# Will this change to a Trainium2 kernel pass its check?

The kernel runs 3 model parts in a row (sdxl, openelm, qwen317) on the 8 cores of one Trainium2 chip. It is written with Tile and Bass and kept as a source tree under src/, which a build step joins into one file. The check builds it, runs it in the instruction-level simulator with the race detector on, and compares the outputs with a reference. The source before the change passes.

## The change

~~~diff
--- a/src/common/arena.py
+++ b/src/common/arena.py
@@ -14,6 +14,18 @@
         self.bytes = -(-size // 32) * 32
     def meets(self, other):
         return self.first <= other.last and other.first <= self.last
+class Use:
+    def __init__(self, name, buffer, shape, first, last, at=0):
+        self.name, self.buffer, self.shape, self.first, self.last, self.at, self.size = name, buffer, shape, first, last, at, 1
+        for n in shape:
+            self.size *= n
+    def view(self, tile):
+        dims = "abcd"[: len(self.shape)]
+        sizes = dict(zip(dims, self.shape))
+        return tile[:, self.at : self.at + self.size].rearrange(f"p ({' '.join(dims)}) -> p {' '.join(dims)}", **sizes)
+    def meets(self, other):
+        apart = self.at >= other.at + other.size or other.at >= self.at + self.size
+        return self.buffer == other.buffer and not apart and self.first <= other.last and other.first <= self.last
 WEIGHTS = [(1, 1), (1, 0.5), (0.5, 0.5), (2, 1), (1, 2), (0, 1), (1, 0), (0.25, 0.5), (0.5, 1)]
 def pack(regions, capacity=SBUF_BYTES):
     for n, (a, b) in enumerate(WEIGHTS):
@@ -37,11 +49,14 @@
         placed.append(r)
     return {r.name: r for r in regions}
 class Arena:
-    def __init__(self, sbuf, psum, regions):
+    def __init__(self, sbuf, psum, regions, uses):
         self.sbuf, self.psum, self.regions, self.now, self.serial = sbuf, psum, pack(regions), 0, 0
-        self.banks, self.turn = {}, {}
+        self.banks, self.turn, self.uses = {}, {}, {u.name: u for u in uses}
+        for u in uses:
+            for other in uses:
+                assert u is other or not u.meets(other), f"{u.name} and {other.name} meet in {u.buffer}"
     def check(self, name):
-        r = self.regions[name]
+        r = self.uses[name] if name in self.uses else self.regions[name]
         assert r.first <= self.now <= r.last, f"{name} is planned for {ORDER[r.first]} to {ORDER[r.last]}, not {ORDER[self.now]}"
     def tile(self, name):
         r = self.regions[name]
--- a/src/common/core.py
+++ b/src/common/core.py
@@ -12,9 +12,15 @@
         self.tiles = {}
     def tile(self, name):
         self.arena.check(name)
+        use = self.arena.uses.get(name)
+        if use:
+            return use.view(self.tile(use.buffer))
         if name not in self.tiles:
             self.tiles[name] = self.arena.tile(name)
         return self.tiles[name]
+    def whole(self, name):
+        self.arena.check(name)
+        return self.tile(self.arena.uses[name].buffer if name in self.arena.uses else name)
     def bank(self, group, shape, dtype=F32):
         return self.arena.bank(group, shape, dtype)
     def find_index(self):
--- a/src/common/exchange.py
+++ b/src/common/exchange.py
@@ -2,12 +2,14 @@
 from concourse.replica_groups import get_cc_xor_peer_info
 from src.common.core import CORES
 GROUPS = [list(range(CORES))]
+PIECES = {"s_op_all": 2, "s_part_all1": 2, "s_part_all0": 2, "q_part_all": 2}
 class Exchange:
     def __init__(self, k):
         self.k, self.block, self.cc, self.sems, self.flying, self.sent, self.arrivals = k, None, None, {}, [], {}, []
-    def open(self, names, sends):
-        self.close()
-        tiles = [self.k.tile(n) for n in names if ":" not in n]
+    def open(self, sends):
+        uses = self.k.arena.uses.values()
+        names = [f"{u.name}:{n}" if n else u.name for u in uses for n in range(PIECES.get(u.name, 1))]
+        tiles = [self.k.tile(n) for n in dict.fromkeys(u.buffer for u in uses)]
         self.block = self.k.tc.collective(replica_groups=GROUPS, shared_outs=[t[:] for t in tiles], sems=len(names) + sends)
         self.cc = self.block.__enter__()
         self.sems, self.local = dict(zip(names, self.cc.sems)), list(self.cc.sems[len(names) :])
@@ -20,10 +22,9 @@
         waits, self.arrivals = self.arrivals, []
         return [self.sent.get(local, arrival) for local, arrival in waits], [arrival for _, arrival in waits]
     def close(self):
-        if self.block is not None:
-            self.settle()
-            self.block.__exit__(None, None, None)
-            self.block = None
+        self.settle()
+        assert not self.local, f"{len(self.local)} sends less than planned"
+        self.block.__exit__(None, None, None)
     def _broadcast(self, name, src, dst, critical, **form):
         dst, local = self.k.tile(name)[:] if dst is None else dst, self.local.pop()
         inc = self.cc.remote_dma_broadcast_einops(dst, src, remote_sem=self.sems[name], local_sem=local, **form)
--- a/src/openelm/attn.py
+++ b/src/openelm/attn.py
@@ -54,6 +54,5 @@
         hT = k.tile(f"o_h2T{half}")
         k.copy("va"[half], hT[:].rearrange("p (m j) q -> p m j q", m=3), src[:, :, :, half, :])
         k.exchange.gather(f"o_h2T_all{half}", hT[:].rearrange("p n q -> p (n q)"), "R p c -> S p R c", critical=half == 0)
-    k.exchange.settle()
     nc.scalar.copy(k.tile("o_x1")[:], out[:])
 
--- a/src/openelm/ffn.py
+++ b/src/openelm/ffn.py
@@ -12,7 +12,7 @@
     return first, ([part[:, j, :] for j in range(4)], lambda mt: hid[:, mt, :], down, 4, cfg.PIECE)
 def critical(k, half, banks):
     first, second = parts(k, half)
-    reads = [k.tile(n) for n in (f"o_h2T_all{half}", f"o_hid{half}", *(f"o_w{n}{j}" for n in ("gate", "up", "down") for j in range(2)))]
+    reads = [k.whole(n) for n in (f"o_h2T_all{half}", f"o_hid{half}", *(f"o_w{n}{j}" for n in ("gate", "up", "down") for j in range(2)))]
     pipeline.mlp(k, banks, reads, first[0], first[7], [(first, [(k.tile(f"o_part{half}"), second)])])
     send_parts(k, half)
 def background(k, half, banks):
--- a/src/openelm/plan.py
+++ b/src/openelm/plan.py
@@ -1,5 +1,5 @@
 from src.common.core import BF16, F32
-from src.sdxl.plan import region
+from src.sdxl.plan import region, use
 SMALL = [
     region("o_cs_in", [64], BF16, "start", "s_oproj"),
     region("o_cs32", [64], F32, "s_ckv", "s_oproj"),
@@ -16,7 +16,8 @@
     *[region(f"o_wq{n}", [2, 3, 768], BF16, "s_ln3", "o_qkv", "s_ffn1") for n in range(2)],
     region("o_wkv", [2, 4, 3, 192], BF16, "s_ln3", "o_qkv", "s_ffn1"),
     *[region(f"o_wo{n}", [2, 1536], BF16, ("s_ln3", "s_red1")[n // 2], "o_wo", ("s_ffn1", "s_red1")[n // 2]) for n in range(3)],
-    *[region(f"o_w{n}{c}", [2, 3, 448], BF16, "s_red1", "q_ffn", load) for n, load in (("gate", None), ("up", "o_attn")) for c in range(2)],
+    *[region(f"o_wgate{c}", [2, 3, 448], BF16, "s_red1", "q_ffn") for c in range(2)],
+    *[region(f"o_wup{c}", [2, 3, 448], BF16, "o_kv", "q_ffn", "o_attn") for c in range(2)],
     *[region(f"o_wdown{n}", [2, 1536], BF16, "o_in", "q_ffn", ("o_attn", "o_ffn0")[n]) for n in range(2)],
 ]
 WORK = [
@@ -30,7 +31,6 @@
     region("o_qkv", [5, 64], BF16, "o_qkv", "o_kv"),
     region("o_QT", [12, 32], BF16, "o_kv", "o_attn"),
     region("o_kvT", [128], BF16, "o_kv", "o_wo"),
-    region("o_kvT_all", [8, 96], BF16, "s_oproj", "o_attn"),
     region("o_V", [2, 3, 65], BF16, "o_in", "o_attn"),
     region("o_vT", [3, 256], BF16, "o_attn", "o_attn"),
     *[region(f"o_p{n}", [256], BF16, "o_attn", "o_attn") for n in range(3)],
@@ -41,16 +41,21 @@
     region("o_h2", [384], BF16, "o_wo", "o_wo"),
     *[region(f"o_h2T{half}", [12, 16], BF16, "o_wo", "o_red0") for half in range(2)],
     region("o_x1", [384], F32, "o_wo", "q_ffn"),
-    *[region(f"o_h2T_all{half}", [8, 192], BF16, "s_oproj", ("o_ffn0", "q_ffn")[half]) for half in range(2)],
     *[region(f"o_act{n}", [128], BF16, "o_ffn0", "q_ffn") for n in range(4)],
     region("o_hid0", [4, 128], BF16, "o_ffn0", "o_ffn0"),
     region("o_hid1", [4, 128], BF16, "o_ffn0", "q_ffn"),
     region("o_part0", [4, 384], BF16, "o_ffn0", "o_red0"),
     region("o_part1", [4, 384], BF16, "o_ffn0", "q_out"),
-    *[region(f"o_part_all{h}", [8, 384], BF16, "o_ffn0", "q_ffn") for h in range(2)],
     region("o_y0", [384], BF16, "o_red0", "q_out"),
     region("o_y1", [384], BF16, "q_ffn", "end"),
-    *[region(f"o_y_all{h}", [8, 384], BF16, "o_ffn0", "end") for h in range(2)],
 ]
 REGIONS = SMALL + WEIGHTS + WORK
+USES = [
+    use("o_kvT_all", "x_d", [8, 96], "s_red1", "o_attn"),
+    *[use(f"o_h2T_all{half}", "x_e", [8, 192], "s_red1", ("o_ffn0", "q_in")[half], 1536 * half) for half in range(2)],
+    use("o_part_all0", "x_a", [8, 384], "o_in", "o_red0"),
+    use("o_part_all1", "x_d", [8, 384], "o_wo", "q_ffn"),
+    use("o_y_all0", "x_b", [8, 384], "q_in", "end"),
+    use("o_y_all1", "x_e", [8, 384], "q_ffn", "end"),
+]
 
--- a/src/qwen317/ffn.py
+++ b/src/qwen317/ffn.py
@@ -10,7 +10,7 @@
     hT, hid = k.tile("q_hT_all"), k.tile("q_hid")
     rhs = lambda n: hT[:, :, 16 * n : 16 * n + 16]
     acts = [k.tile(f"q_act{n}") for n in range(6)]
-    reads = [hT, hid, *(k.tile(f"q_w{n}{j}") for n in ("gate", "up", "down") for j in range(6))]
+    reads = [k.whole("q_hT_all"), hid, *(k.tile(f"q_w{n}{j}") for n in ("gate", "up", "down") for j in range(6))]
     first = (hid, P, cfg.KT, rhs, lambda i, n, cols: weight(k, i, n, cols), cfg.MTS, ACT.Silu, acts)
     parts = []
     for n in range(2):
--- a/src/qwen317/plan.py
+++ b/src/qwen317/plan.py
@@ -1,5 +1,5 @@
 from src.common.core import BF16, F32
-from src.sdxl.plan import region
+from src.sdxl.plan import region, use
 START = {"gate": ["o_attn"] + ["o_ffn0"] * 5, "up": ["o_ffn0"] * 3 + ["q_in"] * 3}
 LOAD = {("gate", j): ["o_ffn0", "q_in", "q_ffn"][j // 2] for j in range(6)} | {("up", j): "q_ffn" for j in range(6)}
 REGIONS = [
@@ -11,13 +11,15 @@
     region("q_rms_sq", [384], BF16, "q_in", "q_in"),
     region("q_h", [384], BF16, "q_in", "q_in"),
     region("q_hT", [16, 16], BF16, "q_in", "q_ffn"),
-    region("q_hT_all", [8, 256], BF16, "o_ffn0", "q_ffn"),
     region("q_place", [4, 128], BF16, "s_ckv", "q_ffn"),
     *[region(f"q_act{n}", [128], BF16, "q_ffn", "q_ffn") for n in range(6)],
     region("q_hid", [6, 128], BF16, "q_ffn", "q_ffn"),
     *[region(f"q_part{n}", [2, 512], BF16, "q_ffn", "end") for n in range(2)],
-    region("q_part_all", [8, 256], BF16, "q_in", "q_out"),
     region("q_y", [256], BF16, "q_out", "end"),
-    region("q_y_all", [8, 256], BF16, "o_ffn0", "end"),
+]
+USES = [
+    use("q_hT_all", "x_c", [8, 256], "o_ffn0", "q_ffn"),
+    use("q_part_all", "x_a", [8, 256], "q_in", "q_out"),
+    use("q_y_all", "x_c", [8, 256], "q_out", "end"),
 ]
 
--- a/src/schedule.py
+++ b/src/schedule.py
@@ -18,7 +18,7 @@
 from src.qwen317 import plan as q_plan
 from src.sdxl import ckv, crossattn, ffn, ln1, load, oproj, qkv, selfattn
 from src.sdxl import config as cfg
-from src.sdxl.plan import REGIONS
+from src.sdxl.plan import REGIONS, USES
 LOADS = [
     "s_wk", "s_wv", "s_wq", "s_mem", "s_wckv", "s_wo",
     *[f"s_w{n}{j}{part}" for n in ("cq", "co") for part in range(2) for j in range(2)],
@@ -26,7 +26,6 @@
     "o_wq0", "o_wq1", "o_wkv", "o_wo0", "o_wo1", "o_wo2", *[f"o_w{n}{c}" for n in ("gate", "up", "down") for c in range(2)],
     *[f"q_wgate{j}" for j in range(6)], *[f"q_wup{j}" for j in range(6)], *[f"q_wdown{m}" for m in range(6)],
 ]
-LAST = ["o_y_all0", "o_y_all1", "q_y_all"]
 def at(k, stage):
     k.arena.now = AT[stage]
     k.stream.pump()
@@ -40,7 +39,7 @@
     consts.early(k, cfg.EPS)
     qkv.prepare(k)
     load.pad(k)
-    k.exchange.open(["s_kv_peer", "s_op_all", "s_op_all:1", "s_ckv_all"], sends=4)
+    k.exchange.open(sends=19)
     consts.moves(k)
     consts.sums(k)
     small = vectors.load(k) + load.own_rows(k)
@@ -67,8 +66,7 @@
     warm(k, 8)
     resume(k, "s_oproj")
     oproj.self_out(k, x1)
-    h3T, h2T = ["s_h3T_all10", "s_h3T_all11", "s_h3T_all0"], ["o_h2T_all0", "o_h2T_all1"]
-    k.exchange.open([*h3T, "s_part_all1", "s_part_all1:1", "o_kvT_all", *h2T, "s_y_all1", "s_part_all0", "s_part_all0:1"], sends=10)
+    k.exchange.settle()
     at(k, "s_cq")
     crossattn.queries(k)
     at(k, "s_cattn")
@@ -105,12 +103,13 @@
     at(k, "o_wo")
     o_attn.project(k)
     k.filler.drain()
+    k.nc.gpsimd.memset(k.tile("s_y_all0")[0:1, 0, 0:1], 0.0)
     ffn.send_parts(k, 0)
+    k.exchange.settle(2)
     warm(k, 14)
     resume(k, "o_ffn0")
-    k.exchange.open(["o_part_all0", "q_hT_all", "o_part_all1", "s_y_all0"], sends=3)
     o_ffn.critical(k, 0, "mm")
-    k.exchange.settle()
+    k.exchange.settle(3)
     k.stream.gate(k.exchange.gates())
     ffn.reduce(k, 0, ffn.begin(k, 0, "wide"))
     ffn.send_out(k, 0)
@@ -125,7 +124,6 @@
     k.stream.gate(k.exchange.gates())
     k.filler.drain()
     o_ffn.send_parts(k, 1)
-    k.exchange.open(["q_part_all", "q_part_all:1", *LAST], sends=2)
 def qwen(k):
     at(k, "q_ffn")
     k.arena.set_banks(tr=(0, 1), mm=(2, 3, 6, 7), bg=(4, 5), wide=(0, 1), warm=(4,))
@@ -147,7 +145,7 @@
 def run_all(tc, ins, outs):
     k = Core(tc, ins, outs)
     with tc.sbuf_pool(name="arena", bufs=1) as sbuf, tc.psum_pool(name="banks", bufs=1) as psum, tc.manual_schedule():
-        k.arena = Arena(sbuf, psum, REGIONS + o_plan.REGIONS + q_plan.REGIONS)
+        k.arena = Arena(sbuf, psum, REGIONS + o_plan.REGIONS + q_plan.REGIONS, USES + o_plan.USES + q_plan.USES)
         loads = {**load.weights(k), **o_load.weights(k), **q_load.weights(k)}
         k.stream = Stream(k, [(name, loads[name]) for name in LOADS])
         k.exchange, k.filler, k.sems = Exchange(k), Filler(), Sems(k)
--- a/src/sdxl/ffn.py
+++ b/src/sdxl/ffn.py
@@ -33,9 +33,9 @@
     rhs = lambda c, mt: k.tile(f"s_wdown{mt // 3}")[:, mt % 3, c * 320 : (c + 1) * 320]
     return [part[:, j, :] for j in range(4)], lhs, rhs, cfg.HT, cfg.QUARTER
 def critical(k, banks):
-    names = ["s_h3T_all10", "s_h3T_all11", "s_hid1", *(f"s_w{n}{j}" for n in ("gate", "up", "down") for j in range(2))]
+    names = ["s_h3T_all10", "s_hid1", *(f"s_w{n}{j}" for n in ("gate", "up", "down") for j in range(2))]
     steps = [(hidden(k, 1, half), [(k.tile(f"s_part1{half}"), down(k, 1, half))]) for half in range(2)]
-    pipeline.mlp(k, banks, [k.tile(n) for n in names], k.tile("s_hid1"), [k.tile(f"s_act{n}") for n in range(5)], steps)
+    pipeline.mlp(k, banks, [k.whole(n) for n in dict.fromkeys(names)], k.tile("s_hid1"), [k.tile(f"s_act{n}") for n in range(5)], steps)
     send_parts(k, 1)
     k.exchange.settle()
 def send_parts(k, par):
--- a/src/sdxl/plan.py
+++ b/src/sdxl/plan.py
@@ -1,8 +1,10 @@
-from src.common.arena import Region
+from src.common.arena import Region, Use
 from src.common.core import BF16, F32, P
 from src.common.stages import AT
 def region(name, shape, dtype, first, last, load=None):
     return Region(name, [P, *shape], dtype, AT[first], AT[last], load and AT[load])
+def use(name, buffer, shape, first, last, at=0):
+    return Use(name, buffer, shape, AT[first], AT[last], at)
 CONSTANTS = [
     region("ident", [128], BF16, "start", "end"),
     region("zeros", [512], BF16, "start", "end"),
@@ -45,7 +47,6 @@
     region("s_hT", [10, 256], BF16, "s_ln1", "s_qkv"),
     region("s_QT", [3, 256], BF16, "s_qkv", "s_attn"),
     region("s_kv", [1418], BF16, "start", "s_attn"),
-    region("s_kv_peer", [1418], BF16, "start", "s_attn"),
     *[region(f"s_P{n}", [512], BF16, "s_attn", "s_attn") for n in range(4)],
     *[region(f"s_PT{n}", [4, 128], BF16, "s_attn", "s_attn") for n in range(4)],
     region("s_nmax", [10], F32, "s_attn", "s_attn"),
@@ -53,11 +54,9 @@
     region("s_mix", [2, 320], BF16, "s_attn", "s_attn"),
     *[region(f"s_mixT{par}", [3, 128], BF16, "s_attn", "s_attn") for par in range(2)],
     *[region(f"s_op{par}", [4, 320], BF16, "s_attn", "s_oproj") for par in range(2)],
-    region("s_op_all", [8, 320], BF16, "start", "s_oproj"),
     region("s_own_rows", [2, 2, 128], BF16, "start", "s_oproj"),
     region("s_memT", [16, 128], BF16, "s_attn", "s_ckv"),
     region("s_ckv", [2, 160], BF16, "s_ckv", "s_cq"),
-    region("s_ckv_all", [8, 2, 160], BF16, "start", "s_cattn"),
     *[region(f"s_c{n}", [1280], BF16, "s_cq", "s_cq") for n in "kv"],
     region("s_kcT", [10, 128], BF16, "s_cq", "s_cattn"),
     region("s_Vc", [20, 65], BF16, "s_cq", "s_cattn"),
@@ -78,19 +77,25 @@
     region("s_ln3_small", [32], F32, "s_ln3", "s_ln3"),
     region("s_h3", [640], BF16, "s_ln3", "s_ln3"),
     *[region(f"s_h3T{n}", [10, 32 if n == "0" else 16], BF16, "s_ln3", "s_red1") for n in ("10", "11", "0")],
-    *[region(f"s_h3T_all1{half}", [8, 160], BF16, "s_oproj", "s_ffn1") for half in range(2)],
-    region("s_h3T_all0", [8, 320], BF16, "s_oproj", "o_wo"),
     *[region(f"s_act{n}", [256], BF16, "s_ffn1", "o_wo") for n in range(5)],
     region("s_hid1", [5, 256], BF16, "s_ffn1", "s_ffn1"),
     region("s_hid0", [5, 256], BF16, "s_red1", "o_wo"),
     *[region(f"s_part1{half}", [4, 320], BF16, "s_ffn1", "o_qkv") for half in range(2)],
-    region("s_part_all1", [8, 320], BF16, "s_oproj", "s_red1"),
     *[region(f"s_part0{half}", [4, 320], BF16, "s_red1", "q_in") for half in range(2)],
-    region("s_part_all0", [8, 320], BF16, "s_oproj", "o_red0"),
     region("s_y1", [320], BF16, "s_red1", "o_red0"),
-    region("s_y_all1", [8, 320], BF16, "s_oproj", "o_wo"),
     region("s_y0", [320], BF16, "o_ffn0", "q_ffn"),
-    region("s_y_all0", [8, 320], BF16, "o_ffn0", "end"),
 ]
-REGIONS = CONSTANTS + SMALL + WEIGHTS + WORK
+BUFFERS = [region(name, [n], BF16, "start", "end") for name, n in (("x_a", 3072), ("x_b", 3072), ("x_c", 2560), ("x_d", 3072), ("x_e", 3072), ("x_f", 2560))]
+REGIONS = CONSTANTS + SMALL + WEIGHTS + WORK + BUFFERS
+USES = [
+    use("s_kv_peer", "x_f", [1418], "start", "s_attn"),
+    use("s_op_all", "x_a", [8, 320], "start", "s_oproj"),
+    use("s_ckv_all", "x_b", [8, 2, 160], "start", "s_cattn"),
+    *[use(f"s_h3T_all1{half}", "x_d", [8, 160], "s_oproj", "s_ffn1", 1280 * half) for half in range(2)],
+    use("s_h3T_all0", "x_c", [8, 320], "s_oproj", "o_wo"),
+    use("s_part_all1", "x_a", [8, 320], "s_cq", "s_red1"),
+    use("s_part_all0", "x_b", [8, 320], "s_co", "o_red0"),
+    use("s_y_all1", "x_f", [8, 320], "s_oproj", "o_attn"),
+    use("s_y_all0", "x_f", [8, 320], "o_wo", "end"),
+]
 
~~~

## Review

The diff replaces four collective blocks by one, opened once with 19 sends, and lets received tiles share six buffers, x_a to x_f. The hunks of src/common/exchange.py remove the close between blocks. Which semaphores and waits does each send of Exchange use, and what do settle, gates and close order?

~~~text
$ cat -n src/common/exchange.py | sed -n '1,75p'
1	from concourse import mybir
2	from concourse.replica_groups import get_cc_xor_peer_info
3	from src.common.core import CORES
4	GROUPS = [list(range(CORES))]
5	class Exchange:
6	    def __init__(self, k):
7	        self.k, self.block, self.cc, self.sems, self.flying, self.sent, self.arrivals = k, None, None, {}, [], {}, []
8	    def open(self, names, sends):
9	        self.close()
10	        tiles = [self.k.tile(n) for n in names if ":" not in n]
11	        self.block = self.k.tc.collective(replica_groups=GROUPS, shared_outs=[t[:] for t in tiles], sems=len(names) + sends)
12	        self.cc = self.block.__enter__()
13	        self.sems, self.local = dict(zip(names, self.cc.sems)), list(self.cc.sems[len(names) :])
14	    def settle(self, count=None):
15	        now, self.flying = (self.flying, []) if count is None else (self.flying[:count], self.flying[count:])
16	        for name, local, inc, src in now:
17	            assert self.k.arena.regions[name].last >= self.k.arena.now, f"{name} is gone, its packets may not be"
18	            self.sent[local] = self.cc.wait_inc(local, inc, acquire_for_writing=[src], block_collective=True)
19	    def gates(self):
20	        waits, self.arrivals = self.arrivals, []
21	        return [self.sent.get(local, arrival) for local, arrival in waits], [arrival for _, arrival in waits]
22	    def close(self):
23	        if self.block is not None:
24	            self.settle()
25	            self.block.__exit__(None, None, None)
26	            self.block = None
27	    def _broadcast(self, name, src, dst, critical, **form):
28	        dst, local = self.k.tile(name)[:] if dst is None else dst, self.local.pop()
29	        inc = self.cc.remote_dma_broadcast_einops(dst, src, remote_sem=self.sems[name], local_sem=local, **form)
30	        self._announce(name, inc, local, self.k.nc.gpsimd.remote_dma_broadcast_local_sem_inc, src, dst, critical)
31	    def _announce(self, name, inc, local, local_inc, src, dst, critical=True):
32	        source = next(n for n, t in self.k.tiles.items() if t.tensor.name == src.tensor.name)
33	        self.flying.append((source, local, local_inc, src))
34	        arrival = self.cc.wait_inc(self.sems[name], inc, acquire=[dst])
35	        if critical:
36	            self.arrivals.append((local, arrival))
37	    def gather(self, name, src, pattern, dst=None, critical=True):
38	        self._broadcast(name, src, dst, critical, repeat=pattern)
39	    def scatter(self, name, src, pattern, dst=None, critical=True):
40	        self._broadcast(name, src, dst, critical, rearrange=pattern)
41	    def swap(self, name, src):
42	        dst, sem, local = self.k.tile(name)[:], self.sems[name], self.local.pop()
43	        for arm in self.k.tc.SwitchCoreId([mybir.EngineType.Pool], n=128):
44	            peer = get_cc_xor_peer_info(arm.logical, 1)
45	            engines = bin(peer.peer_dma_mask).count("1")
46	            self.cc.remote_dma(dst, src, remote_sem=sem, local_sem=local, pid=peer.peer_pid, routing_id=peer.peer_routing_id, dma_engine_mask=peer.peer_dma_mask)
47	        self._announce(name, engines, local, engines, src, dst)
48	    def to_first(self, name, src):
49	        dst, sem = self.k.tile(name)[0 : src.shape[0]], self.sems[name]
50	        for arm in self.k.tc.SwitchCoreId([mybir.EngineType.Pool], n=128):
51	            rank = arm.logical % CORES
52	            if rank:
53	                peer = get_cc_xor_peer_info(arm.logical, rank)
54	                self.cc.remote_dma(dst[:, rank, :], src, remote_sem=sem, pid=peer.peer_pid, routing_id=peer.peer_routing_id, dma_engine_mask=peer.peer_dma_mask)
55	            else:
56	                peers = [get_cc_xor_peer_info(arm.logical + r, r) for r in range(1, CORES)]
57	                self.k.nc.gpsimd.tensor_copy(dst[:, 0, :], src)
58	                self.cc.wait_inc(sem, sum(bin(p.peer_dma_mask).count("1") for p in peers), acquire=[dst])
~~~

The lines show that settle waits on local semaphores, gates hands out arrivals, and to_first (lines 48 to 58) sends without a local semaphore and waits on rank 0 alone. The diff moves settle calls and adds a gpsimd memset in src/schedule.py. In what order do the stages, sends, settles and gates of the old schedule run?

~~~text
$ cat -n src/schedule.py | sed -n '60,139p'
60	    selfattn.attend(k)
61	    k.arena.now = AT["s_ckv"]
62	    ckv.project(k)
63	    x1 = oproj.begin(k)
64	    o_load.rope(k)
65	    o_load.mask(k)
66	    q_inputs.place(k)
67	    warm(k, 8)
68	    resume(k, "s_oproj")
69	    oproj.self_out(k, x1)
70	    h3T, h2T = ["s_h3T_all10", "s_h3T_all11", "s_h3T_all0"], ["o_h2T_all0", "o_h2T_all1"]
71	    k.exchange.open([*h3T, "s_part_all1", "s_part_all1:1", "o_kvT_all", *h2T, "s_y_all1", "s_part_all0", "s_part_all0:1"], sends=10)
72	    at(k, "s_cq")
73	    crossattn.queries(k)
74	    at(k, "s_cattn")
75	    crossattn.attend(k)
76	    at(k, "s_co")
77	    oproj.cross_out(k)
78	    at(k, "s_ln3")
79	    ffn.norm_and_gather(k)
80	    resume(k, "s_ffn1")
81	    k.arena.set_banks(tr=(0, 1), mm=(4, 5, 2, 3), wide=(6,), stat=(7,), warm=(7,))
82	    y1 = ffn.begin(k, 1, "wide")
83	    warm(k, 12)
84	    ffn.critical(k, "mm")
85	    resume(k, "s_red1")
86	    k.arena.set_banks(tr=(0, 1), mm=(2, 3, 6), bg=(4, 5), wide=(6, 3), acc=(7,), stat=(7,), warm=(7,))
87	    k.filler.add(ffn.background(k, 0, "bg"))
88	    k.filler.take(4)
89	    warm(k, 2)
90	    ffn.reduce(k, 1, y1)
91	def openelm(k):
92	    k.arena.now = AT["o_in"]
93	    o_load.pad(k)
94	    k.stream.pump()
95	    k.nc.gpsimd.memset(k.tile("o_V")[:, :, :, 64:65], 1.0)
96	    o_inputs.run(k)
97	    at(k, "o_qkv")
98	    o_qkv.run(k)
99	    at(k, "o_kv")
100	    o_qkv.share_kv(k)
101	    ffn.send_out(k, 1)
102	    resume(k, "o_attn")
103	    ffn.store(k, 1)
104	    o_attn.attend(k)
105	    at(k, "o_wo")
106	    o_attn.project(k)
107	    k.filler.drain()
108	    ffn.send_parts(k, 0)
109	    warm(k, 14)
110	    resume(k, "o_ffn0")
111	    k.exchange.open(["o_part_all0", "q_hT_all", "o_part_all1", "s_y_all0"], sends=3)
112	    o_ffn.critical(k, 0, "mm")
113	    k.exchange.settle()
114	    k.stream.gate(k.exchange.gates())
115	    ffn.reduce(k, 0, ffn.begin(k, 0, "wide"))
116	    ffn.send_out(k, 0)
117	    k.filler.add(o_ffn.background(k, 1, "bg"))
118	    k.filler.take(3)
119	    y1 = o_ffn.begin(k, 0, "wide")
120	    at(k, "o_red0")
121	    o_ffn.total(k, 0, y1)
122	    at(k, "q_in")
123	    q_inputs.run(k, y1)
124	    k.exchange.settle()
125	    k.stream.gate(k.exchange.gates())
126	    k.filler.drain()
127	    o_ffn.send_parts(k, 1)
128	    k.exchange.open(["q_part_all", "q_part_all:1", *LAST], sends=2)
129	def qwen(k):
130	    at(k, "q_ffn")
131	    k.arena.set_banks(tr=(0, 1), mm=(2, 3, 6, 7), bg=(4, 5), wide=(0, 1), warm=(4,))
132	    q_ffn.run(k)
133	    sent = k.exchange.cc.last_trigger
134	    k.exchange.to_first("o_y_all0", k.tile("o_y0")[0:64])
135	    y2 = q_ffn.begin(k)
136	    y1 = o_ffn.begin(k, 1, "bg")
137	    o_ffn.total(k, 1, y1)
138	    k.nc.vector.tensor_copy(k.tile("o_y1")[0:64], y1)
139	    warm(k, 12)
~~~

The lines show one order: ffn.send_parts(k, 0) at 108, o_ffn.critical at 112, reduce at 115, q_inputs at 123. The diff adds settle(2) and settle(3), and settle asserts on the source region, so the exact flying list decides. Where in src/ are settle, gather, scatter, swap, to_first, gates and close called?

~~~text
$ grep -rnE 'settle\(|exchange\.|\.gates\(|last_trigger|exchange\b.*close|to_first\(' src
src/sdxl/selfattn.py:50:    k.exchange.scatter(name, k.tile(f"s_op{par}")[:], "R (S q) j c -> S (j q) R c", dst=dst)
src/sdxl/selfattn.py:75:    k.exchange.settle()
src/sdxl/selfattn.py:83:    k.exchange.settle()
src/sdxl/ckv.py:18:    k.exchange.gather("s_ckv_all", own[:].rearrange("p t c -> p (t c)"), "R p c -> S p R c", dst=k.tile("s_ckv_all")[:].rearrange("p r t c -> p r (t c)"), critical=False)
src/sdxl/ffn.py:20:        k.exchange.gather(f"s_h3T_all{name}", own[:].rearrange("p k n -> p (k n)"), "R p c -> S p R c", critical=par == 1)
src/sdxl/ffn.py:21:    k.exchange.settle()
src/sdxl/ffn.py:40:    k.exchange.settle()
src/sdxl/ffn.py:44:        k.exchange.scatter(name, k.tile(f"s_part{par}{half}")[:], "R (S q) j c -> S (j q) R c", dst=dst, critical=par == 1)
src/sdxl/ffn.py:57:    k.exchange.to_first(f"s_y_all{par}", k.tile(f"s_y{par}")[:])
src/sdxl/qkv.py:27:    k.exchange.swap("s_kv_peer", kv[:])
src/sdxl/qkv.py:28:    k.exchange.arrivals.clear()
src/qwen317/inputs.py:34:    k.exchange.gather("q_hT_all", hT[:].rearrange("p n q -> p (n q)"), "R p c -> S p R c")
src/qwen317/ffn.py:24:        k.exchange.scatter(name, src, "R (S q) j c -> S (j q) R c", dst=k.tile("q_part_all")[64 * n : 64 * n + 64, :, :])
src/qwen317/ffn.py:33:    k.exchange.to_first("q_y_all", y[:])
src/schedule.py:34:    k.stream.gate(k.exchange.gates())
src/schedule.py:43:    k.exchange.open(["s_kv_peer", "s_op_all", "s_op_all:1", "s_ckv_all"], sends=4)
src/schedule.py:71:    k.exchange.open([*h3T, "s_part_all1", "s_part_all1:1", "o_kvT_all", *h2T, "s_y_all1", "s_part_all0", "s_part_all0:1"], sends=10)
src/schedule.py:111:    k.exchange.open(["o_part_all0", "q_hT_all", "o_part_all1", "s_y_all0"], sends=3)
src/schedule.py:113:    k.exchange.settle()
src/schedule.py:114:    k.stream.gate(k.exchange.gates())
src/schedule.py:124:    k.exchange.settle()
src/schedule.py:125:    k.stream.gate(k.exchange.gates())
src/schedule.py:128:    k.exchange.open(["q_part_all", "q_part_all:1", *LAST], sends=2)
src/schedule.py:133:    sent = k.exchange.cc.last_trigger
src/schedule.py:134:    k.exchange.to_first("o_y_all0", k.tile("o_y0")[0:64])
src/schedule.py:140:    k.exchange.to_first("o_y_all1", k.tile("o_y1")[0:64])
src/schedule.py:157:        k.exchange.close()
src/common/exchange.py:14:    def settle(self, count=None):
src/common/exchange.py:24:            self.settle()
src/common/exchange.py:48:    def to_first(self, name, src):
src/openelm/attn.py:51:    k.exchange.settle()
src/openelm/attn.py:56:        k.exchange.gather(f"o_h2T_all{half}", hT[:].rearrange("p n q -> p (n q)"), "R p c -> S p R c", critical=half == 0)
src/openelm/attn.py:57:    k.exchange.settle()
src/openelm/ffn.py:24:    k.exchange.scatter(f"o_part_all{half}", part[:], "R (S q) j c -> S (j q) R c", dst=k.tile(f"o_part_all{half}")[0:64, :, :], critical=half == 0)
src/openelm/qkv.py:37:    k.exchange.gather("o_kvT_all", kvT[:, 0:96], "R p c -> S p R c")
~~~

The grep shows src/openelm/attn.py:51 settles o_kvT_all, so settle(2) likely takes both o_h2T sends and settle(3) the two s_part0 sends plus o_part0. The send at line 127 is now settled only by close at line 157. Which stage is current there, against o_part1 planned to q_out?

~~~text
$ cat -n src/schedule.py | sed -n '129,159p'
129	def qwen(k):
130	    at(k, "q_ffn")
131	    k.arena.set_banks(tr=(0, 1), mm=(2, 3, 6, 7), bg=(4, 5), wide=(0, 1), warm=(4,))
132	    q_ffn.run(k)
133	    sent = k.exchange.cc.last_trigger
134	    k.exchange.to_first("o_y_all0", k.tile("o_y0")[0:64])
135	    y2 = q_ffn.begin(k)
136	    y1 = o_ffn.begin(k, 1, "bg")
137	    o_ffn.total(k, 1, y1)
138	    k.nc.vector.tensor_copy(k.tile("o_y1")[0:64], y1)
139	    warm(k, 12)
140	    k.exchange.to_first("o_y_all1", k.tile("o_y1")[0:64])
141	    ffn.store(k, 0, "sa", behind=sent)
142	    o_ffn.store(k, 0, "sa")
143	    o_ffn.store(k, 1, "a")
144	    at(k, "q_out")
145	    q_ffn.finish(k, y2)
146	    q_ffn.store(k)
147	def run_all(tc, ins, outs):
148	    k = Core(tc, ins, outs)
149	    with tc.sbuf_pool(name="arena", bufs=1) as sbuf, tc.psum_pool(name="banks", bufs=1) as psum, tc.manual_schedule():
150	        k.arena = Arena(sbuf, psum, REGIONS + o_plan.REGIONS + q_plan.REGIONS)
151	        loads = {**load.weights(k), **o_load.weights(k), **q_load.weights(k)}
152	        k.stream = Stream(k, [(name, loads[name]) for name in LOADS])
153	        k.exchange, k.filler, k.sems = Exchange(k), Filler(), Sems(k)
154	        sdxl(k)
155	        openelm(k)
156	        qwen(k)
157	        k.exchange.close()
~~~

The grep lists src/sdxl/ffn.py:40, 44 and 57 as the settle, the scatter and the to_first send; the diff places s_y_all1 and s_y_all0 both in x_f and adds a gpsimd memset between. On which engines do reduce, send_out and store read or write these buffers, and does the memset overlap the read?

~~~text
$ cat -n src/sdxl/ffn.py | sed -n '1,70p'
1	from src.common import mlp, pipeline
2	from src.common.core import ACT, P
3	from src.common.linear import chain
4	from src.common.norms import layer_norm_pair
5	from src.common.order import warm
6	from src.common.rows import halves, strides, turned
7	from src.common.vectors import bias_row, column
8	from src.sdxl import config as cfg
9	def norm_and_gather(k):
10	    x2, h3 = k.tile("s_x2"), k.tile("s_h3")
11	    layer_norm_pair(k, halves(h3), halves(x2), cfg.EPS, "s_ln3", lambda: warm(k, 3), lambda: warm(k, 6))
12	    turn = turned(k, strides(h3, 5))[:].rearrange("p m (j h r q) -> p (m j) h r q", j=2, h=2, r=2)
13	    tmp = k.tile("s_ln3_t")
14	    view = lambda ap: ap.rearrange("p k (h q) -> p k h q", q=16)
15	    for name, halves_of in (("10", slice(0, 1)), ("11", slice(1, 2)), ("0", slice(0, 2))):
16	        own, par, n = k.tile(f"s_h3T{name}"), int(name[0]), 16 * (halves_of.stop - halves_of.start)
17	        gain, bias = (column(k, f"sdxl_{v}_m", "vectors5").unsqueeze(2).to_broadcast([P, 10, n]) for v in "gb")
18	        k.nc.vector.tensor_mul(view(tmp[:, :, 0:n]), turn[:, :, halves_of, par, :], view(gain))
19	        k.nc.vector.tensor_add(own[:], tmp[:, :, 0:n], bias)
20	        k.exchange.gather(f"s_h3T_all{name}", own[:].rearrange("p k n -> p (k n)"), "R p c -> S p R c", critical=par == 1)
21	    k.exchange.settle()
22	def hidden(k, par, half=None):
23	    hT = k.tile("s_h3T_all0" if half is None else f"s_h3T_all1{half}")
24	    lo, tokens = (0, 256) if half is None else (128 * half, 128)
25	    own = lambda t: t[..., lo : lo + tokens]
26	    rhs = lambda n: hT[:, :, 16 * n : 16 * n + 16] if half is not None else hT[:, :, n * 32 : (n + 1) * 32].rearrange("p r (h q) -> p h r q", h=2)
27	    weight = lambda i, n, cols: k.tile(f"s_w{('gate', 'up')[i]}{n % 2}")[:, n // 2, cols]
28	    acts, bias = [own(k.tile(f"s_act{n}")) for n in range(5)], tuple(column(k, f"sdxl_b_{n}") for n in ("gate", "up"))
29	    return k.tile(f"s_hid{par}")[:, :, lo : lo + tokens], tokens, cfg.KT, rhs, weight, range(0, cfg.HID, P), ACT.Gelu_apprx_tanh, acts, bias
30	def down(k, par, half):
31	    hid, part = k.tile(f"s_hid{par}"), k.tile(f"s_part{par}{half}")
32	    lhs = lambda mt: hid[:, mt, half * P : (half + 1) * P]
33	    rhs = lambda c, mt: k.tile(f"s_wdown{mt // 3}")[:, mt % 3, c * 320 : (c + 1) * 320]
34	    return [part[:, j, :] for j in range(4)], lhs, rhs, cfg.HT, cfg.QUARTER
35	def critical(k, banks):
36	    names = ["s_h3T_all10", "s_h3T_all11", "s_hid1", *(f"s_w{n}{j}" for n in ("gate", "up", "down") for j in range(2))]
37	    steps = [(hidden(k, 1, half), [(k.tile(f"s_part1{half}"), down(k, 1, half))]) for half in range(2)]
38	    pipeline.mlp(k, banks, [k.tile(n) for n in names], k.tile("s_hid1"), [k.tile(f"s_act{n}") for n in range(5)], steps)
39	    send_parts(k, 1)
40	    k.exchange.settle()
41	def send_parts(k, par):
42	    for half, name in enumerate((f"s_part_all{par}", f"s_part_all{par}:1")):
43	        dst = k.tile(f"s_part_all{par}")[64 * half : 64 * half + 64, :, :]
44	        k.exchange.scatter(name, k.tile(f"s_part{par}{half}")[:], "R (S q) j c -> S (j q) R c", dst=dst, critical=par == 1)
45	def begin(k, par, group):
46	    ps, x2, row = k.bank(group, [P, cfg.QUARTER]), k.tile("s_x2"), bias_row(k, "sdxl_b_down")
47	    for jj in range(2):
48	        k.nc.tensor.matmul(ps[:], k.spread[:, 2 * par + jj, :], x2[:, jj * 320 : (jj + 1) * 320], start=jj == 0, stop=False)
49	    for j4 in range(4):
50	        k.nc.tensor.matmul(ps[32 * j4 : 32 * j4 + 32, :], k.ones[0:1, 0:32], row[:, j4 * 320 : (j4 + 1) * 320], start=False, stop=False)
51	    return ps
52	def reduce(k, par, ps):
53	    got, y = k.tile(f"s_part_all{par}"), k.tile(f"s_y{par}")
54	    chain(k.nc, ps[:], ((k.by_piece[:], got[:, r, :]) for r in range(8)), first=False)
55	    k.nc.vector.tensor_copy(y[:], ps[:])
56	def send_out(k, par):
57	    k.exchange.to_first(f"s_y_all{par}", k.tile(f"s_y{par}")[:])
58	def store(k, par, engines="s", behind=None):
59	    every = k.tile(f"s_y_all{par}")
60	    rows = k.outs[0].rearrange("(h s q r) n -> r h q s n", h=2, s=8, r=2)
61	    for j4 in range(4):
62	        for half in range(2):
63	            at = 32 * j4 + 16 * half
64	            k.store(rows[par, half, :, :, j4 * 320 : (j4 + 1) * 320], every[at : at + 16, :, :], engines[half % len(engines)], behind)
65	def background(k, par, banks):
66	    yield from mlp.hidden(k, banks, *hidden(k, par))
67	    for half in range(2):
68	        yield from mlp.down(k, banks, *down(k, par, half))
~~~

Line 144 sets q_out before close, within o_part1's q_out. Lines 58 to 64 show store reads s_y_all1 in eight slices of 16 partitions, while the memset touches partition 0 and element 0. Hazard: stores 2 to 8 may still read x_f when peers send s_y_all0. Where is k.store defined, and who uses reads in pipeline.mlp?

~~~text
$ grep -rnE 'def (store|mlp|chain|resume|warm|pump|gate|begin|_store)\b|\.store\(|behind|SwitchCoreId|reads\b' src
src/sdxl/ffn.py:45:def begin(k, par, group):
src/sdxl/ffn.py:58:def store(k, par, engines="s", behind=None):
src/sdxl/ffn.py:64:            k.store(rows[par, half, :, :, j4 * 320 : (j4 + 1) * 320], every[at : at + 16, :, :], engines[half % len(engines)], behind)
src/sdxl/oproj.py:10:def begin(k):
src/qwen317/ffn.py:13:    reads = [hT, hid, *(k.tile(f"q_w{n}{j}") for n in ("gate", "up", "down") for j in range(6))]
src/qwen317/ffn.py:21:    pipeline.mlp(k, "mm", reads, hid, acts, [(first, parts)], together=2, turns=turns)
src/qwen317/ffn.py:25:def begin(k):
src/qwen317/ffn.py:34:def store(k):
src/qwen317/ffn.py:37:        k.store(rows[:, :, j * cfg.PIECE : (j + 1) * cfg.PIECE], every[16 * j : 16 * j + 16, :, :], "sa"[j % 2])
src/schedule.py:33:def resume(k, stage):
src/schedule.py:103:    ffn.store(k, 1)
src/schedule.py:141:    ffn.store(k, 0, "sa", behind=sent)
src/schedule.py:142:    o_ffn.store(k, 0, "sa")
src/schedule.py:143:    o_ffn.store(k, 1, "a")
src/schedule.py:146:    q_ffn.store(k)
src/common/core.py:22:    def store(self, out, in_, engine="s", behind=None):
src/common/core.py:25:        if behind is not None:
src/common/core.py:26:            after(self.tc, made.ins, behind.ins, "stores must not hold up an exchange")
src/common/stream.py:10:    def gate(self, gates):
src/common/stream.py:28:    def pump(self, until=None):
src/common/order.py:17:def warm(k, count, cols=512, ps=None):
src/common/linear.py:1:def chain(nc, out, pairs, first=True):
src/common/exchange.py:43:        for arm in self.k.tc.SwitchCoreId([mybir.EngineType.Pool], n=128):
src/common/exchange.py:50:        for arm in self.k.tc.SwitchCoreId([mybir.EngineType.Pool], n=128):
src/common/pipeline.py:87:def mlp(k, group, reads, hid, acts, steps, together=1, turns=None):
src/common/pipeline.py:100:    done[k.sems.pe, chains] = reads
src/common/pipeline.py:112:def products(k, group, reads, part, outs, lhs, rhs, mts, cols):
src/common/pipeline.py:115:    done = {(k.sems.pe, len(outs)): reads, (k.sems.act, len(outs) - half): [part, *banks.ps], (k.sems.dve, half): [part, *banks.ps]}
src/openelm/ffn.py:15:    reads = [k.tile(n) for n in (f"o_h2T_all{half}", f"o_hid{half}", *(f"o_w{n}{j}" for n in ("gate", "up", "down") for j in range(2)))]
src/openelm/ffn.py:16:    pipeline.mlp(k, banks, reads, first[0], first[7], [(first, [(k.tile(f"o_part{half}"), second)])])
src/openelm/ffn.py:25:def begin(k, half, group):
src/openelm/ffn.py:32:def store(k, half, engines="s", behind=None):
src/openelm/ffn.py:35:        k.store(rows[half, :, :, j * cfg.PIECE : (j + 1) * cfg.PIECE], every[16 * j : 16 * j + 16, :, :], engines[j % len(engines)], behind)
~~~

The grep places store at src/common/core.py:22 and reads at src/common/pipeline.py:87 to 115, where reads are tied to a semaphore count. The memset hazard is open. What does k.store issue, on which queue and for which cores?

~~~text
$ cat -n src/common/core.py | sed -n '1,60p'
1	from concourse import mybir
2	from src.common.order import after
3	BF16, F32 = mybir.dt.bfloat16, mybir.dt.float32
4	ACT = mybir.ActivationFunctionType
5	ALU = mybir.AluOpType
6	X = mybir.AxisListType.X
7	P = 128
8	CORES = 8
9	class Core:
10	    def __init__(self, tc, ins, outs):
11	        self.tc, self.nc, self.ins, self.outs = tc, tc.nc, ins, outs
12	        self.tiles = {}
13	    def tile(self, name):
14	        self.arena.check(name)
15	        if name not in self.tiles:
16	            self.tiles[name] = self.arena.tile(name)
17	        return self.tiles[name]
18	    def bank(self, group, shape, dtype=F32):
19	        return self.arena.bank(group, shape, dtype)
20	    def find_index(self):
21	        self.pid, self.pool_pid, self.act_pid = (e.partition_id() for e in (self.nc.sync, self.nc.gpsimd, self.nc.scalar))
22	    def store(self, out, in_, engine="s", behind=None):
23	        queue, pid = {"s": (self.nc.sync, self.pid), "a": (self.nc.scalar, self.act_pid)}[engine]
24	        made = queue.dma_start(out=out, in_=in_, cond=pid == 0)
25	        if behind is not None:
26	            after(self.tc, made.ins, behind.ins, "stores must not hold up an exchange")
27	    def copy(self, engine, out, in_):
28	        return (self.nc.scalar.copy if engine == "a" else self.nc.vector.tensor_copy)(out, in_)
~~~

src/common/core.py:22 holds store; the other open point is the whole-buffer reads that the diff hands to pipeline.mlp, where x_d is only filled by 2560 of its 3072 elements at s_ffn1. What does mlp do with reads at lines 87 to 115: real accesses, or releases and acquisitions of tiles?

~~~text
$ cat -n src/common/pipeline.py | sed -n '60,130p'
60	                    first, last = t == 0 and i == 0 and mt % per == 0, t == len(turns) - 1 and i == len(slots) - 1
61	                    made = nc.tensor.matmul(bank, weight(which, m, cols), rhs(m), start=first, stop=last and mt % per == per - 1)
62	                if t < len(turns) - 1 or (mt % per < per - 1 and mt < n_mt - 1):
63	                    continue
64	                ev.made(made)
65	                for x in range(mt - mt % per, mt + 1):
66	                    bank = ps[:, x % per * tokens : (x % per + 1) * tokens]
67	                    if which == 0:
68	                        gates.append(ev.by("a", n, ev.chains, lambda: nc.scalar.activation(acts[x][:], bank, act)))
69	                    else:
70	                        nc.vector.wait_ge(*gates[x])
71	                        ready.append(ev.by("v", n, ev.chains, lambda: nc.vector.tensor_mul(hid[:, x, :], bank, acts[x][:])))
72	    return ready
73	def down(k, ev, ready, outs, lhs, rhs, mts, cols, together=1):
74	    nc = k.nc
75	    for first in range(0, len(outs), together):
76	        taken = [ev.banks.take() for _ in range(together)]
77	        for mt in range(mts):
78	            if first == 0 and ready:
79	                nc.tensor.wait_ge(*ready[mt])
80	            for c, (n, ps) in enumerate(taken, first):
81	                last = nc.tensor.matmul(ps[:, 0:cols], lhs(mt), rhs(c, mt), start=mt == 0, stop=mt == mts - 1)
82	                if mt == mts - 1:
83	                    ev.made(last)
84	        for c, (n, ps) in enumerate(taken, first):
85	            copy = (nc.scalar.copy, nc.vector.tensor_copy)[c % 2]
86	            ev.by("av"[c % 2], n, ev.chains - together + c - first + 1, lambda: copy(outs[c], ps[:, 0:cols]))
87	def mlp(k, group, reads, hid, acts, steps, together=1, turns=None):
88	    chains, act, dve, done = 0, 0, 0, {}
89	    for first, parts in steps:
90	        n = len(first[5])
91	        chains, act, dve = chains + 2 * (n if turns is None else -(-n * first[1] // 512)), act + n, dve + n
92	        for tile, args in parts:
93	            outs = len(args[0])
94	            chains, act, dve = chains + outs, act + (outs + 1) // 2, dve + outs // 2
95	            done[k.sems.act, act], done[k.sems.dve, dve] = [tile], [tile]
96	    banks = Banks(k, group, 512)
97	    columns = [k.tile("vectors")] if len(steps[0][0]) > 8 else []
98	    done[k.sems.act, act] += [*acts, *columns, *banks.ps]
99	    done[k.sems.dve, dve] += [hid, *acts, *columns, *banks.ps]
100	    done[k.sems.pe, chains] = reads
101	    with k.tc.tile_critical(name="mlp", done=done):
102	        ev = Evacuations(k, banks)
103	        for first, parts in steps:
104	            if turns is None:
105	                ready = hidden(k, ev, *first)
106	            else:
107	                hid, tokens, _, *rest = first
108	                ready = rounds(k, ev, hid, tokens, turns, *rest)
109	            for _, args in parts:
110	                down(k, ev, ready, *args, together)
111	                ready = None
112	def products(k, group, reads, part, outs, lhs, rhs, mts, cols):
113	    banks = Banks(k, group, cols, len(outs))
114	    half = len(outs) // 2
115	    done = {(k.sems.pe, len(outs)): reads, (k.sems.act, len(outs) - half): [part, *banks.ps], (k.sems.dve, half): [part, *banks.ps]}
116	    with k.tc.tile_critical(name="products", done=done):
117	        down(k, Evacuations(k, banks), None, outs, lhs, rhs, mts, cols)
~~~

The store slices and the memset overlap on partition 0 alone, so the granularity of Tile's write tracking decides whether the memset waits for one store or for eight. What do the docs pages say of overlap, dependencies and write-after-read tracking on tile slices?

~~~text
$ grep -rnE 'overlap|granular|write-after-read|WAR\b|whole tile|bounding|shared_outs|block_collective' docs
(library or docs, not printed)
~~~

The docs matches do not yet say whether a small write waits for disjoint reads; docs/trainium-docs/programming-models/02-tile.md:48 to 87 points to waits at reuse and to remote writes into a tile listed in shared_outs. In store, src/sdxl/ffn.py:63 and 64, slices start every 16 partitions. What does that page require of a signal before peers write?

~~~text
$ cat -n docs/trainium-docs/programming-models/02-tile.md | sed -n '76,135p'
(library or docs, not printed)
~~~

The page, line 87, in its part on reusing the bytes of released pools, asks that a signal which admits other cores' writes name the tile: in release, in synchronizes of remote_sem_update, or in shared_outs of the collective. Nothing so far orders stores 2 to 8 with the memset. In lib/concourse, do sends inside a collective release shared_outs, or does its entry alone?

~~~text
$ grep -rnE 'shared_outs|block_collective|acquire_for_writing|def last_trigger' lib/concourse
(library or docs, not printed)
~~~

The grep leads to lib/concourse/tile.py, lines 607 to 692; matches alone did not say whether a send releases shared_outs. If every send waits for all earlier readers of x_f, the memset slice is harmless. Which earlier accesses do entry and sends wait for?

~~~text
$ cat -n lib/concourse/tile.py | sed -n '598,676p'
(library or docs, not printed)
~~~

The lines say that data readiness is declared by the acquire lists of wait_inc and is not implied by the token; they name no wait of a send on readers of shared_outs. The memset thus remains the one guard seen for x_f. Does the check report the unordered stores against the peers' s_y_all0 writes?

## Verdict

1. One collective replaces four, and received tiles share x_a to x_f. The ready signal of the old third opening (src/schedule.py:111) is gone; before, s_y_all1 and s_y_all0 also had separate regions.
2. Now s_y_all1 and s_y_all0 both start at offset 0 of x_f. Line 103 calls ffn.store(k, 1), which issues eight sync DMAs on core 0, each reading 16 partitions (src/sdxl/ffn.py:61-64, src/common/core.py:24).
3. The new gpsimd memset writes partition 0, row 0, element 0. It overlaps the slice 0 to 15 alone, so it likely waits for the first store; stores of partitions 16 to 127 get no wait from it.
4. Core 0 then sends s_part_all0. A peer reduces it and sends s_y_all0 through to_first, writing dst[:, rank, :] on all partitions of core 0 (src/common/exchange.py:54). Core 0's own copy at line 57 overlaps every store, but peers do not wait for it.
5. Settle counts: src/openelm/attn.py:51 takes o_kvT_all, settle(2) likely both o_h2T sends, settle(3) two s_part0 sends and o_part0. Close runs at q_out, the end of o_part1.
6. Whole-buffer reads are done lists at a PE count (src/common/pipeline.py:100), not accesses.
7. Open: the number of semaphores, and reuse of x_a to x_e, where data flow and PE order likely serve.
8. Weightiest: stores 2 to 8 against peers' writes to x_f, a data race.

Forecast: data race.

## The check

~~~text
tile_stack_sdxl_openelm_qwen317.py: 37 modules, 1650 lines
E   concourse.bass_interp.WorkerRaceCondition: Worker process crashed during simulation: 1 (exit code 1)
E   Worker 1 raised bass_rust.RaceCondition: Multi-core race on x_f_140: prior op issued by core 0, current op issued by core 3 (detected on core 0)
E   WRITE(x_f_140) without proper synchronization with prior op READ(x_f_140) that updates DMAHW2_88 to 48, but this WRITE only waited on DMAHW2_88 >= 32. The prior op is SDMA packets on HWDGE queue of SP (qSPDynamicHW) engines 0,1,2,3,4,5,6,7,8,9,10,11,12,13,14,15 (#70 on engine 0).
E   Prior Instruction I-2251 :  SP DMACopy out=[dt.bfloat16@out_0_set:R[SP_tmp_7751][[2560, 16], [40960, 8], [1, 320]], R64[SP_bcreg1_lo:SP_bcreg1_hi]] in=[dt.bfloat16@x_f_140_set+40960:[[2560, 16], [320, 8], [1, 320]], R64[SP_bcreg1_lo:SP_bcreg1_hi]] queue=qSPDynamicHW mode=Copy oob_is_err=False cce_op=AluOpType.bypass single_packet=False ant_dge_precooked=True  update:S[DMAHW2_88]+=16 layer=timed_kernel
E   Current Instruction I-2658 :  PL RemoteDMAHostgenTriggerAnt wait:S[monotonic_255]>=R[Pool_monotonic_255_cnt] out=[dt.bfloat16@x_f_140_set+960:[[2560, 128], [1, 320]]] in=[dt.bfloat16@s_y0_2639_set:[[320, 128], [1, 320]]] local_sem_update=SyncUpdate(sync_type='semaphore', id=177, ant_name='DMAHOSTGEN2_88', update_mode='sem-add-imm', update_value=16, update_reg=None) dma_engine_masks=[65535] alu_ops=[0] n_srcs=[1] n_dsts=[1] dst_core_ids=[4] dst_routing_ids=[0] dst_write_sems=[124] dst_write_sem_names=['collective_12_88'] src_core_ids=[256] src_read_sems=[256] src_read_sem_names=['']  layer=timed_kernel
E   Prior READ AP: PhysicalAccessPattern(ap=[[2560, 16], [320, 8], [1, 320]], offset=40960, dtype=dt.bfloat16, dynamic_ap_info=None, memref='x_f_140', memsetref='x_f_140_set', shape_register=None, bass_ap=None)
E   Current WRITE AP: PhysicalAccessPattern(ap=[[2560, 128], [1, 320]], offset=960, dtype=dt.bfloat16, dynamic_ap_info=None, memref='x_f_140', memsetref='x_f_140_set', shape_register=None, bass_ap=None)
E   Shadow view of prior READ:1587
E   Shadow view of current WRITE:1404
E   Prior Instruction Traceback:
E     File "test_sim_stack_sdxl_openelm_qwen317.py", line 1161, in test_tile_stack_sdxl_openelm_qwen317
E       _rtest()
E     File "test_sim_stack_sdxl_openelm_qwen317.py", line 867, in test_tile_stack_sdxl_openelm_qwen317
E       _ret = tile_stack_sdxl_openelm_qwen317_kernel(tc, ins, outs)
E     File "src/main.py:8, in tile_stack_sdxl_openelm_qwen317_kernel
E       schedule__run_all(tc, ins, outs)
E     File "src/schedule.py:153, in schedule__run_all
E       schedule__openelm(k)
E     File "src/schedule.py:101, in schedule__openelm
E       sdxl_ffn__store(k, 1)
E     File "src/sdxl/ffn.py:64, in sdxl_ffn__store
E       k.store(rows[par, half, :, :, j4 * 320 : (j4 + 1) * 320], every[at : at + 16, :, :], engines[half % len(engines)], behind)
E     File "src/common/core.py:30, in store
E       made = queue.dma_start(out=out, in_=in_, cond=pid == 0)
E   Current Instruction Traceback:
E     File "test_sim_stack_sdxl_openelm_qwen317.py", line 1161, in test_tile_stack_sdxl_openelm_qwen317
E       _rtest()
E     File "test_sim_stack_sdxl_openelm_qwen317.py", line 867, in test_tile_stack_sdxl_openelm_qwen317
E       _ret = tile_stack_sdxl_openelm_qwen317_kernel(tc, ins, outs)
E     File "src/main.py:8, in tile_stack_sdxl_openelm_qwen317_kernel
E       schedule__run_all(tc, ins, outs)
E     File "src/schedule.py:153, in schedule__run_all
E       schedule__openelm(k)
E     File "src/schedule.py:115, in schedule__openelm
E       sdxl_ffn__send_out(k, 0)
E     File "src/sdxl/ffn.py:57, in sdxl_ffn__send_out
E       k.exchange.to_first(f"s_y_all{par}", k.tile(f"s_y{par}")[:])
E     File "src/common/exchange.py:55, in to_first
E       self.cc.remote_dma(dst[:, rank, :], src, remote_sem=sem, pid=peer.peer_pid, routing_id=peer.peer_routing_id, dma_engine_mask=peer.peer_dma_mask)
E     File "concourse/tile.py", line 1128, in remote_dma
1 failed
~~~

## Finding the cause

The answer is yes: the detector reports a READ of x_f by core 0 at element offset 40960, with a row pitch of 2560, thus from partition 16, against core 3's s_y0 write. Its wait reached DMAHW2_88 >= 32, not 48. Does a memset of element 0 on all partitions order all eight stores?

The message names a read of x_f by the sync store of src/sdxl/ffn.py:64, called at src/schedule.py:101, and the s_y_all0 write of to_first from core 3. The store starts at 40960 / 2560 = partition 16, so it is a slice after the first. Core 0 permits that write by sending s_part_all0, which peers reduce before ffn.send_out(k, 0). The guard the change set ahead of that send is the gpsimd memset of s_y_all0[0:1, 0, 0:1]. It overlaps partition 0 alone, so it likely waits for the first store alone; the message shows that the store from partition 16 was not waited for. Placing s_y_all1 and s_y_all0 together in x_f made the missing wait matter.

~~~diff
--- a/src/schedule.py
+++ b/src/schedule.py
@@ -103,7 +103,7 @@
     at(k, "o_wo")
     o_attn.project(k)
     k.filler.drain()
-    k.nc.gpsimd.memset(k.tile("s_y_all0")[0:1, 0, 0:1], 0.0)
+    k.nc.gpsimd.memset(k.tile("s_y_all0")[:, 0, 0:1], 0.0)
     ffn.send_parts(k, 0)
     k.exchange.settle(2)
     warm(k, 14)
~~~

The check likely passes: the memset now overlaps each of the eight stores and holds the s_part_all0 sends on the gpsimd queue until they finish. Core 0's own copy later rewrites row 0, so the zeros do not reach the output. A race in another shared buffer is the remaining doubt.

~~~text
tile_stack_sdxl_openelm_qwen317.py: 37 modules, 1650 lines
Relative error of output 0 in the simulator: 5.028e-03
Relative error of output 1 in the simulator: 6.243e-03
Relative error of output 2 in the simulator: 7.350e-03
1 passed
~~~

## Why

The change puts s_y_all1 and s_y_all0 into one buffer, x_f, and opens no new collective between them. Core 0 stores s_y_all1 by eight sync DMAs of 16 partitions each (src/sdxl/ffn.py:61-64). The gpsimd memset placed before ffn.send_parts(k, 0) touched partition 0 alone. The detector reported core 3's s_y0 send, writing x_f, against the store starting at partition 16: the write had waited for DMAHW2_88 >= 32, while that store raises it to 48. Widening the memset to all partitions, the one edit, made the check pass; the runs do not show which other stores lacked a wait.

In these runs, separate regions with a collective opened between the old store and the new send held, as did one shared buffer with an all-partition memset before send_parts, while a one-partition memset failed.

Read before the verdict: src/common/exchange.py:1-75, src/schedule.py:60-139, src/schedule.py:129-159, src/sdxl/ffn.py:1-70, src/common/core.py:1-60, src/common/pipeline.py:60-130, docs/trainium-docs/programming-models/02-tile.md:76-135, lib/concourse/tile.py:598-676.
